# Will this change to a Trainium2 kernel pass its check?

The kernel runs 4 model parts in a row (aimv2, gmlpb, mamba370, rnnt) on the 8 cores of one Trainium2 chip. It is written with Tile and Bass and kept as a source tree under src/, which a build step joins into one file. The check builds it, runs it in the instruction-level simulator with the race detector on, and compares the outputs with a reference. The source before the change passes.

## The change

~~~diff
--- a/src/aimv2/dense.py
+++ b/src/aimv2/dense.py
@@ -79,11 +79,8 @@
         gelued = k.act.n
         for _ in range(2):
             turned = turn.copy(nc.vector, k.dve)
-        gate_up.later_out(k, 1, (k.bank[2], k.bank[4]), sums)
-        k.act.hold(nc.tensor, gelued)
-        sums = gate_up.later(k, 2, (k.bank[6], k.bank[7]))
         last = k.pe.n
-        end = gate_up.later_out(k, 2, (k.bank[6], k.bank[7]), sums)
+        end = gate_up.later_out(k, 1, (k.bank[2], k.bank[4]), sums)
         finished(k, "wposT", turned)
         finished(k, ["bank0", "bank1"], turned, (k.pe, last))
         finished(k, "bank2", (k.dve, end), (k.pe, last))
--- a/src/aimv2/down.py
+++ b/src/aimv2/down.py
@@ -18,16 +18,16 @@
     for f in range(lo, hi):
         for n in range(2):
             k.stream.ready(nc.tensor, f"down{n}{f // 8}")
-            last = nc.tensor.matmul(bank[D * n:D * n + D, :], k["hid"][:, f, ABC:ABC + D], k[f"down{n}{f // 8}"][:, f % 8, :], start=f == 0, stop=f == TILES - 1)
+            last = nc.tensor.matmul(bank[D * n:D * n + D, :], k["hid"][:, f, ABC:ABC + D], k[f"down{n}{f // 8}"][:, f % 8, :], start=f == lo, stop=f == hi - 1)
         if f == hi - 1:
             k.pe(last)
         if f % 2:
             yield
-def release(k):
-    for n in range(2):
-        for j in range(3):
+def release(k, *pieces):
+    for j in pieces:
+        for n in range(2):
             k.stream.release(f"down{n}{j}", k.pe, k.pe.n)
-def rest_out(k, bank, count):
+def rest_out(k, bank, count, name):
     k.pe.hold(k.nc.vector, count)
-    finished(k, "y0_1", (k.dve, k.dve(k.nc.vector.tensor_tensor(k["y0_1"][:], bank[:], k["x1_1"][:], ALU.add))))
+    finished(k, name, (k.dve, k.dve(k.nc.vector.tensor_tensor(k[name][:], bank[:], k["x1_1"][:], ALU.add))))
 
--- a/src/aimv2/gate_up.py
+++ b/src/aimv2/gate_up.py
@@ -4,7 +4,7 @@
 WHOLE = [(6, 2)]
 PART = [(8, 5), (13, 5), (18, 4)]
 GROUPS = AHEAD + WHOLE + PART
-LATER = [(8, 4), (12, 4), (16, 3), (19, 3)]
+LATER = [(8, 4), (12, 5), (17, 5)]
 FIRST, LAST, ALL = (0, ABC), (ABC, D), (0, OWN)
 def _weight(k, which, f):
     if f < 20:
--- a/src/common/outputs.py
+++ b/src/common/outputs.py
@@ -25,15 +25,14 @@
             k.nc.sync.dma_start(out=to, in_=fro)
 def gather_early(k, after):
     with k.tc.issue_after(after.ins):
-        y1, y0 = gather(k, ("y1_all", 768, 512, _tokens(k["y1"], ABC)), ("y0_all", 768, 1024, _tokens(k["y0_0"], ABC)))
-    rest, = gather(k, ("y0_rest", 512, 1024, _last(k["y0_1"])))
-    return y1, y0, rest
-def store_early(k, y1, y0, rest):
+        return gather(k, ("y1_all", 768, 512, _tokens(k["y1"], ABC)), ("y0_all", 768, 1024, _tokens(k["y0_0"], ABC)))
+def store_early(k, y1, y0):
     for lo in (0, 384):
         store(k, k.outs[1][lo:lo + 384, :], y1[lo:lo + 384, :])
     store(k, k.outs[0][0:768, :], y0[:])
+def late(k):
+    rest, = gather(k, ("y0_rest", 512, 1024, _last(k["y0_1"])))
     store(k, k.outs[0][768:1280, :], rest[:])
-def late(k):
     y2, = gather(k, ("y2_all", 512, 1024, _tokens(k["y2"], AB)))
     store(k, k.outs[2], y2[:])
     y3, = gather(k, ("y3_all", 480, 512, _halves(k["y3"])))
--- a/src/gmlpb/dense_out.py
+++ b/src/gmlpb/dense_out.py
@@ -26,22 +26,22 @@
         pe.hold(nc.vector, c)
         added = dve(nc.vector.tensor_tensor(y[:], k.bank[5][0:ABC, :], k["y0_0"][:, 0:512], ALU.add))
         finished(k, "y1", (dve, added))
-        first_sums(k, 1, k.bank[7], 12, 16)
-        rest = Feed(rest_sums(k, k.bank[0], 0, 22))
-        rest.take(5)
+        first_sums(k, 1, k.bank[7], 9, 16)
+        rest = Feed(rest_sums(k, k.bank[0], 0, 10))
+        rest.take(1)
         sent = norm_in(k, added, k.bank[6])
         finished(k, "send4", (dve, sent))
         copied = turned(k, added, k.bank[1])
         finished(k, "y1T", (k.act, copied))
-        rest.take(3)
+        rest.take(2)
         first = first_sums(k, 1, k.bank[7], 16)
         first_out(k, 1, k.bank[7], count=first)
         rest.drain()
         summed = pe.n
-        release(k)
+        release(k, 0)
         last = warm(k, k.bank[4], 1, 64)
         k.pool(nc.gpsimd.memset(k["pre"][:, :, 0:4], 0.0))
-        rest_out(k, k.bank[0], summed)
+        rest_out(k, k.bank[0], summed, "x1_1")
         finished(k, ["bank0", "bank1", "bank5", "bank6", "bank7"], (pe, summed), (dve, dve.n), (k.act, copied))
         finished(k, "bank4", (pe, last))
         behind(k)
--- a/src/gmlpb/spatial.py
+++ b/src/gmlpb/spatial.py
@@ -29,9 +29,9 @@
         for b in range(4):
             finished(k, f"bank{b}", (pe, pe.n), copied[b])
         behind(k)
-        sums = gate_up.later(k, 3, (k.bank[5], k.bank[6]))
-        gate_up.later_out(k, 3, (k.bank[5], k.bank[6]), sums)
+        sums = gate_up.later(k, 2, (k.bank[5], k.bank[6]))
+        gate_up.later_out(k, 2, (k.bank[5], k.bank[6]), sums)
         tap_diagonals(k)
-        last = first_sums(k, 1, k.bank[7], 0, 12)
+        last = first_sums(k, 1, k.bank[7], 0, 9)
         finished(k, "bank7", (pe, last))
 
--- a/src/mamba370/sequence.py
+++ b/src/mamba370/sequence.py
@@ -1,5 +1,6 @@
+from src.aimv2.down import release, rest_sums
 from src.common.lanes import Steps
-from src.common.pe import warm
+from src.common.pe import Feed, warm
 from src.common.section import behind, finished, section
 from src.mamba370 import link, steps
 from src.mamba370.mix import Mix
@@ -90,5 +91,8 @@
         finished(k, "send5_0", s.at["F0"])
         finished(k, "send5_1", s.at["F1"])
         behind(k)
-        warm(k, k.bank[7], 8)
+        s.need(nc.tensor, "behind")
+        Feed(rest_sums(k, bank[0], 10, 22)).drain()
+        release(k, 1, 2)
+        warm(k, k.bank[7], 1)
 
--- a/src/rnnt/last.py
+++ b/src/rnnt/last.py
@@ -1,3 +1,4 @@
+from src.aimv2.down import rest_out
 from src.common.dims import LN_EXP, SIGMOID
 from src.common.pe import Feed
 from src.common.section import behind, finished, section
@@ -39,6 +40,8 @@
         def after(i):
             if i == 0:
                 own.rows_out(k, 0, at["rows0"], k.bank[2])
+            if i == 1:
+                rest_out(k, k.bank[0], None, "y0_1")
             if i == 5:
                 at["added"] = own.add(k, 1, scale, (k.bank[3], k.bank[2]), at["sums"])[1]
             if i == 6:
~~~

## Review

The change splits the down projection of the last tokens into two partial sums, moves one part to sequence.py and its output to last.py, and regroups the gate_up pieces. Which files does src/ hold, so that placement and ordering code can be located?

~~~text
$ wc -l src/*
     1 src/NAME
    78 src/aimv2/attend.py
    87 src/aimv2/attention.py
     8 src/aimv2/config.py
    90 src/aimv2/dense.py
    32 src/aimv2/down.py
    69 src/aimv2/gate_up.py
    31 src/aimv2/loads.py
    44 src/aimv2/norm.py
    48 src/aimv2/plan.py
    61 src/aimv2/project.py
    43 src/aimv2/qkv.py
    40 src/aimv2/scores.py
   206 src/build.py
    19 src/common/arena.py
    42 src/common/consts.py
    10 src/common/dims.py
    22 src/common/exchange.py
    36 src/common/kit.py
    42 src/common/lanes.py
    15 src/common/norms.py
    40 src/common/outputs.py
    40 src/common/pe.py
    27 src/common/section.py
    44 src/common/stream.py
    43 src/common/vectors.py
     2 src/gmlpb/config.py
    74 src/gmlpb/dense_in.py
    47 src/gmlpb/dense_out.py
    33 src/gmlpb/loads.py
    25 src/gmlpb/plan.py
    31 src/gmlpb/position.py
    36 src/gmlpb/spatial.py
    26 src/main.py
     4 src/mamba370/config.py
    33 src/mamba370/link.py
    12 src/mamba370/loads.py
    52 src/mamba370/mix.py
    73 src/mamba370/own.py
    46 src/mamba370/plan.py
    48 src/mamba370/project.py
    93 src/mamba370/sequence.py
    55 src/mamba370/steps.py
    26 src/mamba370/weights.py
     1 src/rnnt/config.py
    19 src/rnnt/drive.py
    50 src/rnnt/last.py
    14 src/rnnt/loads.py
    70 src/rnnt/loop.py
   100 src/rnnt/mlp.py
    23 src/rnnt/plan.py
    40 src/schedule.py
  2251 total
~~~

The file listing gave sequence.py 93 lines. Which banks does the sequence section use in lines 1 to 80?

~~~text
$ cat -n src/mamba370/sequence.py | sed -n '1,80p'
1	from src.common.lanes import Steps
2	from src.common.pe import warm
3	from src.common.section import behind, finished, section
4	from src.mamba370 import link, steps
5	from src.mamba370.mix import Mix
6	from src.mamba370.project import Project, in_order
7	from src.rnnt.loads import biases
8	EXP = "exp_and_others"
9	def sequence(k):
10	    nc, bank = k.nc, k.bank
11	    act, dve = (nc.scalar, k.act), (nc.vector, k.dve)
12	    with section(k, "mamba_sequence"):
13	        s = Steps(k)
14	        p, mix = Project(k, s), Mix(k, s, bank[5:7])
15	        in_order(k, s)
16	        s.need(nc.sync, "in4")
17	        k.stream.issue("mwo11")
18	        rows = biases(k, k.io[0])
19	        p.dense("3", bank[1])
20	        steps.sizes(k, s, bank[7])
21	        p.evac("3", *dve)
22	        p.dense("2", bank[2])
23	        steps.logs(k, s, bank[7])
24	        nc.scalar.preload_act_table_set(EXP)
25	        p.dense("0", bank[0])
26	        p.evac("2", *dve)
27	        steps.softplus(k, s)
28	        steps.run(k, s, bank[7])
29	        p.dense("1", bank[1], "E3")
30	        p.evac("0", *act)
31	        steps.parts(k, s, bank[7])
32	        steps.rows(k, s, bank[7])
33	        p.evac("1", *act)
34	        p.conv("2", bank[3])
35	        steps.rows_out(k, s, bank[7])
36	        p.conv("3", bank[4])
37	        p.tanh("2")
38	        mix.spread(0)
39	        p.silu("2")
40	        mix.spread(1)
41	        p.tanh("3")
42	        mix.cut(0)
43	        p.conv("1", bank[3], "U2")
44	        p.silu("3")
45	        mix.near(0)
46	        mix.cut(1)
47	        p.conv("0", bank[4], "U3")
48	        p.tanh("1")
49	        mix.near(1)
50	        link.links(k, s, [bank[2], bank[0], bank[7]])
51	        p.silu("1")
52	        p.tanh("0")
53	        p.dense("z1", bank[1], "E1")
54	        link.diagonal(k, s)
55	        mix.far(0)
56	        p.silu("0")
57	        link.behind(k, s)
58	        mix.acc = bank[3:5]
59	        mix.spread(2)
60	        mix.skip(0, "U1")
61	        link.turn_values(k, s, bank[7], "behind")
62	        mix.far(1)
63	        mix.cut(2)
64	        mix.join(0)
65	        mix.spread(3)
66	        mix.skip(1, "U0")
67	        p.dense("z0", bank[2], "behind")
68	        k.stream.release("wf", k.pe, k.pe.n)
69	        p.tanh("z1")
70	        link.values(k, s, bank[7])
71	        mix.near(2)
72	        mix.product(0)
73	        mix.cut(3)
74	        mix.join(1)
75	        mix.far(2)
76	        mix.product(1)
77	        p.silu("z1")
78	        p.tanh("z0")
79	        mix.near(3)
80	        mix.join(2)
~~~

The file listing gave last.py 50 lines. At which point does the new rest_out run, and which banks does last.py pass?

~~~text
$ cat -n src/rnnt/last.py | sed -n '1,50p'
1	from src.common.dims import LN_EXP, SIGMOID
2	from src.common.pe import Feed
3	from src.common.section import behind, finished, section
4	from src.mamba370 import own
5	from src.rnnt import loop, mlp
6	from src.rnnt.drive import drive
7	def last(k):
8	    nc = k.nc
9	    with section(k, "last"):
10	        nc.scalar.preload_act_table_set(LN_EXP)
11	        gained, squared = own.gains_out(k)
12	        k.dve.hold(nc.gpsimd, gained[1])
13	        padded = k.pool(nc.gpsimd.memset(k["trC"][:], 0.0))
14	        state = loop.first(k, k.bank[5])
15	        first = Feed(own.w_out(k, 0, gained, (k.bank[2], k.bank[7])))
16	        first.take(4)
17	        scale = own.sums(k, squared[1], k.bank[1])
18	        nc.scalar.preload_act_table_set(SIGMOID)
19	        first.drain()
20	        ready = own.add(k, 0, scale, (k.bank[2], k.bank[7]), k.pe.n)
21	        loop.early(k, state)
22	        driven = drive(k, ready)
23	        k.pool.hold(nc.vector, padded)
24	        rest = Feed(own.w_out(k, 1, gained, (k.bank[3], k.bank[2])))
25	        at = {}
26	        def between(i):
27	            if i == 0:
28	                at["rows0"] = own.rows(k, 0, ready[1], k.bank[2])
29	                k.pe.hold(nc.sync)
30	                k.stream.issue("rdn1")
31	            if i > 0:
32	                rest.take(2)
33	            if i == 4:
34	                at["sums"] = k.pe.n
35	            if i == 6:
36	                at["rows1"] = own.rows(k, 1, at["added"], k.bank[5])
37	            if i == 8:
38	                mlp.early(k, k.dve.n)
39	        def after(i):
40	            if i == 0:
41	                own.rows_out(k, 0, at["rows0"], k.bank[2])
42	            if i == 5:
43	                at["added"] = own.add(k, 1, scale, (k.bank[3], k.bank[2]), at["sums"])[1]
44	            if i == 6:
45	                own.rows_out(k, 1, at["rows1"], k.bank[5])
46	        end = loop.loop(k, driven, between, after)
47	        nc.scalar.preload_act_table_set(LN_EXP)
48	        end = mlp.mlp(k, end)
49	        finished(k, "y3", (k.dve, end))
50	        behind(k)
~~~

The file listing gave schedule.py 40 lines. In which order do the sections run, and which slots do the loads take?

~~~text
$ cat -n src/schedule.py | sed -n '1,40p'
1	from src.aimv2 import loads as aimv2_loads
2	from src.aimv2.attention import attention
3	from src.aimv2.dense import dense
4	from src.common import exchange, outputs
5	from src.common.dims import ABC
6	from src.gmlpb import loads as gmlpb_loads
7	from src.gmlpb.dense_out import dense_out
8	from src.gmlpb.spatial import spatial
9	from src.mamba370 import loads as mamba_loads
10	from src.mamba370.sequence import sequence
11	from src.rnnt.last import last
12	from src.rnnt import loads as rnnt_loads
13	LOADS = [*gmlpb_loads.POSITION, *aimv2_loads.FIRST, *mamba_loads.W_IN, *aimv2_loads.DOWN[0], *gmlpb_loads.W_IN, *aimv2_loads.DOWN[1][:2],
14	         *gmlpb_loads.W_OUT, aimv2_loads.DOWN[1][2], *rnnt_loads.GATES, *mamba_loads.W_OUT[0], *mamba_loads.W_OUT[1], *rnnt_loads.DENSE]
15	SLOT = [*range(14), 1,
16	        0, 2, 3,
17	        4, 5, 6,
18	        7, 0, 2,
19	        8, 9,
20	        10, 11, 12,
21	        7, 0, 2, 10,
22	        13, 1, 11, 4,
23	        5, 6, 8, 9, 12]
24	def run(k):
25	    attention(k)
26	    turn = "R e S t -> S e R t"
27	    exchange.send(k, (k["recv1a"][:], k["send1a"][:], turn), (k["recv1b"][:], k["send1b"][:], turn))
28	    dense(k)
29	    exchange.send(k, (k["recv2"][0:ABC], k["gvn"][:].rearrange("p (s f) -> p s f", s=8), "R t S f -> S t R f"))
30	    spatial(k)
31	    exchange.send(k, *[(k[f"recv3_{q}"][:], k[f"send3_{q}"][:], "R f S t -> S f R t") for q in range(2)])
32	    dense_out(k)
33	    exchange.send(k, (k["recv4"][:], k["send4"][:], "R p q l -> S p R q l"))
34	    arrived = k.nc.gpsimd.tensor_copy(k["ghalf"][0:1, 0:1], k["recv4"][0:1, 0, 0, 0:1])
35	    early = outputs.gather_early(k, arrived)
36	    sequence(k)
37	    outputs.store_early(k, *early)
38	    exchange.send(k, *[(k[f"recv5_{f}"][:], k[f"send5_{f}"][:], "R p S l -> S p R l") for f in range(2)])
39	    last(k)
40	    outputs.late(k)
~~~

The file listing gave aimv2/plan.py 48 lines. Which addresses does the plan give to the aimv2 tensors?

~~~text
$ cat -n src/aimv2/plan.py | sed -n '1,48p'
1	from src.aimv2.config import DIM, T, TILES
2	from src.common.arena import CONST, EXTRA, RECV
3	from src.common.arena import WORK as W
4	from src.common.dims import ABC, BF16, D, F32, OWN
5	XN, PT = 4, 8
6	PLAN = {
7	    "hT": (W, [128, 8, T], BF16),
8	    "wqkv": (W + 20480, [128, 3, 8, 128], BF16),
9	    "qT": (W + 26624, [128, T], BF16),
10	    "kT": (W + 29184, [128, T], BF16),
11	    "v": (W + 31744, [128, 10, 132], BF16),
12	    "garows": (W + 34400, [128, 8], BF16),
13	    "ga": (W + 34400 + 256, [128, 8], F32),
14	    "stats1": (W + 34688, [128, 2, 16], F32),
15	    "junk": (W + 34816, [128, DIM], BF16),
16	    "squares": (W + 31744, [128, DIM], BF16),
17	    **{f"xn{i}": (W + 36864 + 2048 * i, [128, DIM], BF16) for i in range(XN)},
18	    **{f"xt{i}": (W + 45056 + 2048 * i, [128, DIM], BF16) for i in range(TILES)},
19	    **{f"pT{i}": (W + 38912 + 1024 * i, [128, 512], BF16) for i in range(PT)},
20	    "diag": (W + 47104, [128, 4, 128], BF16),
21	    "nmb0": (W + 48128, [128, 512], BF16),
22	    "nmb1": (W + 49152, [128, 512], BF16),
23	    "mixn": (W + 50176, [128, 4, 128], BF16),
24	    "send1a": (RECV + 14848, [128, 8, ABC], BF16),
25	    "send1b": (EXTRA + 6144, [128, 8, D], BF16),
26	    "mx": (CONST + 5216, [128, 10, 4], F32),
27	    "nm": (CONST + 5376, [128, 10], F32),
28	    "rinv": (CONST + 5440, [128, 12], F32),
29	    "recv1a": (RECV, [128, 8, ABC], BF16),
30	    "recv1b": (RECV + 1536, [128, 8, D], BF16),
31	    "x1_0": (W, [ABC, DIM], F32),
32	    "x1_1": (W + 4096, [128, 512], F32),
33	    "h2_0": (W + 6144, [ABC, DIM], BF16),
34	    "h2_1": (W + 8192, [128, 512], BF16),
35	    "h2T": (W + 9216, [128, 8, OWN], BF16),
36	    "y0_0": (W + 12352, [ABC, DIM], BF16),
37	    "y0_1": (W + 14400, [128, 512], BF16),
38	    "stats2": (W + 15424, [128, 16], F32),
39	    "hid": (W + 32768, [128, 22, OWN], BF16),
40	    "sg0": (W + 39808, [128, 3, OWN], BF16),
41	    "sg1": (W + 40768, [128, 3, OWN], BF16),
42	    "dth": (W + 15488, [128, 5, D], BF16),
43	    "dpart": (W + 55968, [128, 5, D], F32),
44	    "xo_0": (W + 59136, [ABC, DIM], BF16),
45	    "xo_1": (W + 61184, [128, 512], BF16),
46	    "gm_0": (W + 62208, [ABC, DIM], BF16),
47	    "gm_1": (W + 64256, [128, 512], BF16),
48	}
~~~

The aimv2 plan showed x1_1 at W+4096, y0_1 at W+14400 and hid at W+32768, so hazard one is that a mamba or rnnt tile lies over hid, x1_1 or y0_1 while the moved code runs. Where does the mamba plan put its tiles?

~~~text
$ cat -n src/mamba370/plan.py | sed -n '1,46p'
1	from src.common.arena import EXTRA, RECV
2	from src.common.arena import WORK as W
3	from src.common.dims import AB, BF16, CORES, F32
4	from src.mamba370.config import DIM, T
5	PLAN = {
6	    "dtap": (W + 41728, [128, 16, 128], BF16),
7	    "dskip": (W + 45824, [128, 2, 128], BF16),
8	    "hn": (W + 16896, [AB, 512], BF16),
9	    "mjunk": (W + 17920, [AB, 512], BF16),
10	    "send4": (W + 18944, [128, 4, AB], BF16),
11	    "mstats": (W + 64896, [128, 8], F32),
12	    "recv4": (RECV + 8704, [128, CORES, 4, AB], BF16),
13	    "mhT": (W + 20448, [128, 4, T], BF16),
14	    "pre": (W + 24544, [128, 4, 516], BF16),
15	    "u": (W + 28672, [128, 4, T], BF16),
16	    "zs": (W + 9728, [128, 2, T], BF16),
17	    **{n: (EXTRA + 64 * i, [128, 4, 4], F32) for i, n in enumerate(("xb", "ab", "da", "runp"))},
18	    "parts": (EXTRA + 256, [128, 4, 12], BF16),
19	    "runt": (EXTRA + 384, [128, 4, 4], F32),
20	    "run3": (W + 47872, [12, T], BF16),
21	    "runc": (W + 51968, [128, 4, 4], F32),
22	    "dtc": (W + 52032, [128, 4, 4], F32),
23	    "vd": (W + 52096, [128, 4, 4, 64], BF16),
24	    "gt": (W + 54144, [128, 1280], BF16),
25	    "fd0": (W + 56704, [128, 1280], BF16),
26	    "fd1": (W + 16896, [128, 1280], BF16),
27	    "lt0": (W + 59264, [128, 1280], BF16),
28	    "lt1": (W + 61824, [128, 1280], BF16),
29	    "dg0": (W + 6144, [128, 4, 128], F32),
30	    "dg1": (W + 49920, [128, 4, 128], F32),
31	    "th0": (W, [128, T], BF16),
32	    "th1": (W + 1024, [128, T], BF16),
33	    "th2": (W + 2048, [128, T], BF16),
34	    "th3": (W + 3072, [128, T], BF16),
35	    "send5_0": (EXTRA + 6144, [128, CORES, AB], BF16),
36	    "send5_1": (EXTRA + 7168, [128, CORES, AB], BF16),
37	    "recv5_0": (RECV + 12800, [128, CORES, AB], BF16),
38	    "recv5_1": (RECV + 13824, [128, CORES, AB], BF16),
39	    "mg": (W + 24576, [128, 2, CORES, AB], BF16),
40	    "sq": (W + 26624, [128, 2, CORES, AB], BF16),
41	    "y2": (W + 22528, [AB, DIM], BF16),
42	    "y1T": (W + 19712, [128, 4, AB], BF16),
43	    "mrs": (W + 28672, [128, AB], F32),
44	    "mpart": (W + 28928, [128, 4, AB], F32),
45	    **{f"y2T{n}": (W + 29952 + 512 * n, [128, 4, AB], BF16) for n in range(2)},
46	}
~~~

Hazard two is that an rnnt tile lies over x1_1 or y0_1 in the last section, where rest_out now reads x1_1 and writes y0_1. Where does the rnnt plan put its tiles?

~~~text
$ cat -n src/rnnt/plan.py | sed -n '1,23p'
1	from src.common.arena import EXTRA
2	from src.common.arena import WORK as W
3	from src.common.dims import A, BF16, F32, SEQ
4	PLAN = {
5	    "drive_r": (W + 42272, [128, 4, A], BF16),
6	    "drive_z": (W + 42752, [128, 4, A], BF16),
7	    "drive_n": (W + 43232, [128, 4, A], F32),
8	    "h0T": (W + 44192, [128, 4, SEQ], BF16),
9	    **{n: (W + 44256 + 96 * i, [128, 4, SEQ], F32) for i, n in enumerate(("state0", "state1", "rg", "zg", "ng", "rn", "rn2", "gap", "part"))},
10	    "trC": (W + 53536, [128, 4, 64], BF16),
11	    "bmd": (EXTRA + 4352, [128, 128], BF16),
12	    "x3": (W + 54048, [128, 4, 64], F32),
13	    "rxb": (W + 55072, [128, 4, 64], BF16),
14	    "rhT": (W + 55584, [128, 4, 64], BF16),
15	    "rtmp": (W + 56096, [128, 4, 64], F32),
16	    "rhid": (W + 57120, [128, 16, 64], BF16),
17	    "y3": (W + 59168, [128, 2, 128], BF16),
18	    "xlo": (W + 59680, [128, 4, 64], BF16),
19	    "xc": (W + 60192, [128, 4, 64], F32),
20	    "xg": (W + 61216, [128, 4, 64], F32),
21	    "xsq": (W + 62240, [128, 4, 64], BF16),
22	    "xrs": (W + 62752, [128, 64], F32),
23	}
~~~

The plans show th3 of mamba ending at W+4096 if T is 512 and dg0 starting at W+6144, on either side of x1_1, while u stands before hid at W+32768. The moved sum leaves a live value in bank 0 from the end of sequence until rest_out in last. Which lines in src/rnnt name a PSUM bank?

~~~text
$ grep -rnE 'bank\[|banks|bank\b.*(for|Ring)' src/rnnt
src/rnnt/drive.py:10:        out = k.bank[bank][:, 0:4 * A].rearrange("p (t a) -> p t a", t=4)
src/rnnt/last.py:14:        state = loop.first(k, k.bank[5])
src/rnnt/last.py:15:        first = Feed(own.w_out(k, 0, gained, (k.bank[2], k.bank[7])))
src/rnnt/last.py:17:        scale = own.sums(k, squared[1], k.bank[1])
src/rnnt/last.py:20:        ready = own.add(k, 0, scale, (k.bank[2], k.bank[7]), k.pe.n)
src/rnnt/last.py:24:        rest = Feed(own.w_out(k, 1, gained, (k.bank[3], k.bank[2])))
src/rnnt/last.py:28:                at["rows0"] = own.rows(k, 0, ready[1], k.bank[2])
src/rnnt/last.py:36:                at["rows1"] = own.rows(k, 1, at["added"], k.bank[5])
src/rnnt/last.py:41:                own.rows_out(k, 0, at["rows0"], k.bank[2])
src/rnnt/last.py:43:                at["added"] = own.add(k, 1, scale, (k.bank[3], k.bank[2]), at["sums"])[1]
src/rnnt/last.py:45:                own.rows_out(k, 1, at["rows1"], k.bank[5])
src/rnnt/loop.py:6:    return bank[:, 0:4 * SEQ].rearrange("p (t b) -> p t b", t=4)
src/rnnt/loop.py:10:    out = _sums(k.bank[bank])
src/rnnt/loop.py:16:    return mm(k, _sums(k.bank[bank]), k["ident"][:], _slot(k[f"drive_{name}"], i), start)
src/rnnt/loop.py:26:    return {bank: _back(k, bank, gate, k["h0T"], True) for bank, gate in BACK if bank != N}
src/rnnt/loop.py:47:        read[R] = act(nc.scalar.activation(rg[:], _sums(k.bank[R]), ACT.Sigmoid))
src/rnnt/loop.py:50:        dve(nc.vector.tensor_tensor(rn[:], rg[:], _sums(k.bank[N]), ALU.mult))
src/rnnt/loop.py:56:        read[Z] = act(nc.scalar.activation(zg[:], _sums(k.bank[Z]), ACT.Sigmoid))
src/rnnt/mlp.py:8:    return k.bank[7][:, 0:256].rearrange("p (j t) -> p j t", j=4)
src/rnnt/mlp.py:23:    warm(k, k.bank[3], 1)
src/rnnt/mlp.py:29:        last = nc.tensor.matmul(k.bank[1][:, 0:64], k["ones"][:], k["rxb"][:, j, :], start=j == 0, stop=j == 3)
src/rnnt/mlp.py:31:    warm(k, k.bank[3], 2)
src/rnnt/mlp.py:34:    c = dve(nc.vector.scalar_tensor_tensor(k["xc"][:], wide(k.bank[1][:, 0:64]), -1 / 512, k["x3"][:], ALU.mult, ALU.add))
src/rnnt/mlp.py:43:        last = nc.tensor.matmul(k.bank[0][:, 0:64], k["ones"][:], k["xsq"][:, j, :], start=j == 0, stop=j == 3)
src/rnnt/mlp.py:45:    act.hold(nc.vector, rstd(k, k["xrs"][:], k.bank[0][:, 0:64], [(pe, c)], 1 / 512))
src/rnnt/mlp.py:50:                mm(k, k.bank[6][32 * j:32 * j + 32, 128 * h:128 * h + 128], k[part][:, j, HALF * h:HALF * h + 32], k["ident"][:], n == h == 0)
src/rnnt/mlp.py:51:    warm(k, k.bank[3], 2)
src/rnnt/mlp.py:64:        bank = k.bank[2 + g]
src/rnnt/mlp.py:69:                last = nc.tensor.matmul(bank[:, 64 * i:64 * i + 64], k[f"rup{f // 8}"][:, kt, 128 * (f % 8):128 * (f % 8) + 128], k["rhT"][:, kt], start=kt == 0, stop=kt == 3)
src/rnnt/mlp.py:75:            dve(nc.vector.tensor_tensor(k["rtmp"][:], bank[:, 0:256].rearrange("p (i t) -> p i t", i=4), bias[:, 4 * g:4 * g + 4].unsqueeze(2).to_broadcast([128, 4, 64]), ALU.add))
src/rnnt/mlp.py:81:                last = nc.scalar.activation(out[:, i], bank[:, 64 * i:64 * i + 64], ACT.Relu, bias=bias[:, 4 * g + i:4 * g + i + 1])
src/rnnt/mlp.py:85:    nc, pe, dve, bank = k.nc, k.pe, k.dve, k.bank[6]
src/rnnt/mlp.py:91:                last = mm(k, bank[32 * j:32 * j + 32, 128 * h:128 * h + 128], k["rhid"][:, f, HALF * h:HALF * h + 32], k[f"rdn{f // 8}"][:, f % 8, 128 * j:128 * j + 128],
src/rnnt/mlp.py:97:    return dve(nc.vector.tensor_tensor(k["y3"][:], bank[:, 0:256].rearrange("p (h f) -> p h f", h=2), k["bmd"][:].unsqueeze(1).to_broadcast([128, 2, 128]), ALU.add))
~~~

The bank uses that link makes between line 50 of sequence.py and the behind mark decide whether bank 0 is free at the moved sum. What does link.py read from bank 0 and what does the behind step mark?

~~~text
$ cat -n src/mamba370/link.py | sed -n '1,33p'
1	from src.common.dims import ALU, BF16
2	from src.mamba370.config import BEHIND, BLOCKS, T
3	def links(k, s, banks):
4	    nc = k.nc
5	    s.places = ((banks[0], 0), (banks[1], 0), (banks[2], 0), (banks[1], 384))
6	    s.need(nc.tensor, "U2", "U3")
7	    for a, (bank, at) in enumerate(s.places):
8	        t0 = 128 * a
9	        s.mark(f"L{a}", k.pe, nc.tensor.matmul(bank[:, at:at + T - t0], k["u"][:, 2, t0:t0 + 128], k["u"][:, 3, t0:T], start=True, stop=True))
10	def diagonal(k, s):
11	    s.need(k.nc.vector, "L3")
12	    for a, (bank, at) in enumerate(s.places):
13	        last = k.nc.vector.tensor_tensor(k["gt"][:, 128 * a:128 * a + 128], bank[:, at:at + 128], k["causal"][:], ALU.mult)
14	    s.mark("diagonal", k.dve, last)
15	def behind(k, s):
16	    s.need(k.nc.scalar, "diagonal")
17	    for a in range(3):
18	        bank, at = s.places[a]
19	        lo, n = BEHIND[a]
20	        last = k.nc.scalar.copy(k["gt"][:, BLOCKS + lo:BLOCKS + lo + n], bank[:, at + 128:at + 128 + n])
21	    s.mark("behind", k.act, last)
22	def turn_values(k, s, bank, *after):
23	    nc, ps = k.nc, bank[:].bitcast(BF16)
24	    s.need(nc.tensor, "U0", "U1", *after)
25	    for r in range(4):
26	        for f in range(2):
27	            last = nc.tensor.transpose(ps[:, 256 * r + 128 * f:256 * r + 128 * f + 128], k["u"][:, f, 128 * r:128 * r + 128], k["ident"][:])
28	    s.mark("V", k.pe, last)
29	def values(k, s, bank):
30	    nc = k.nc
31	    s.need(nc.vector, "V", "dtc")
32	    dt = k["dtc"][:].rearrange("p r h -> p (r h)").unsqueeze(2).to_broadcast([128, 16, 64])
33	    s.mark("vd", k.dve, nc.vector.tensor_tensor(k["vd"][:].rearrange("p r h e -> p (r h) e"), bank[:].bitcast(BF16).rearrange("p (g e) -> p g e", e=64), dt, ALU.mult))
~~~

The link lines showed that the behind mark on act waits for the diagonal mark on dve, and together they read banks 2, 0 and 7. Which bank numbers do R, Z and N have in the rnnt loop, and does bank 0 appear there while it holds the moved sum?

~~~text
$ cat -n src/rnnt/loop.py | sed -n '1,70p'
1	from src.common.dims import ACT, ALU, SEQ, STEPS
2	from src.common.pe import flip, mm
3	R, N, Z = 4, 1, 6
4	BACK = ((R, 0), (N, 2), (Z, 1))
5	def _sums(bank):
6	    return bank[:, 0:4 * SEQ].rearrange("p (t b) -> p t b", t=4)
7	def _slot(t, i):
8	    return t[:, :, SEQ * i:SEQ * i + SEQ]
9	def _back(k, bank, gate, state, fresh):
10	    out = _sums(k.bank[bank])
11	    for t in range(4):
12	        for kt in range(4):
13	            last = mm(k, out[:, t], k[f"rback{kt // 2}"][:, kt % 2, gate, 128 * t:128 * t + 128], state[:, kt, :], fresh and t == kt == 0, kt == 3)
14	    return k.pe(last)
15	def _drive(k, bank, name, i, start=True):
16	    return mm(k, _sums(k.bank[bank]), k["ident"][:], _slot(k[f"drive_{name}"], i), start)
17	def first(k, bank):
18	    nc, dve = k.nc, k.dve
19	    view, c = flip(k, bank, k["h0"][:], SEQ, 4)
20	    k.pe.hold(nc.vector, c)
21	    dve(nc.vector.tensor_copy(k["h0T"][:], view))
22	    return dve(nc.vector.tensor_copy(k["state0"][:], view))
23	def early(k, ready):
24	    k.dve.hold(k.nc.tensor, ready)
25	    k.stream.ready(k.nc.tensor, "rback0", "rback1")
26	    return {bank: _back(k, bank, gate, k["h0T"], True) for bank, gate in BACK if bank != N}
27	def loop(k, driven, between, after):
28	    nc, pe, act, dve = k.nc, k.pe, k.act, k.dve
29	    rg, zg, ng, rn, rn2, gap, part = (k[n] for n in ("rg", "zg", "ng", "rn", "rn2", "gap", "part"))
30	    read, moved = {}, 0
31	    for i in range(STEPS):
32	        old, new = k[f"state{i % 2}"], k[f"state{1 - i % 2}"]
33	        state = _slot(k["trC"], i - 1) if i else k["h0T"]
34	        done = {}
35	        for bank, gate in BACK:
36	            name = {R: "r", Z: "z"}.get(bank)
37	            if name and i:
38	                act.hold(nc.tensor, read[bank])
39	                _drive(k, bank, name, i)
40	            dve.hold(nc.tensor, moved)
41	            if name and not i:
42	                dve.hold(nc.tensor, driven[name])
43	                done[bank] = pe(_drive(k, bank, name, 0, False))
44	            else:
45	                done[bank] = _back(k, bank, gate, state, not name)
46	        pe.hold(nc.scalar, done[R])
47	        read[R] = act(nc.scalar.activation(rg[:], _sums(k.bank[R]), ACT.Sigmoid))
48	        act.hold(nc.vector, read[R])
49	        pe.hold(nc.vector, done[N])
50	        dve(nc.vector.tensor_tensor(rn[:], rg[:], _sums(k.bank[N]), ALU.mult))
51	        dve.hold(nc.vector)
52	        c = dve(nc.vector.tensor_tensor(rn2[:], rn[:], _slot(k["drive_n"], i), ALU.add))
53	        dve.hold(nc.scalar, c)
54	        c = act(nc.scalar.activation(ng[:], rn2[:], ACT.Tanh))
55	        pe.hold(nc.scalar, done[Z])
56	        read[Z] = act(nc.scalar.activation(zg[:], _sums(k.bank[Z]), ACT.Sigmoid))
57	        act.hold(nc.vector, c)
58	        dve(nc.vector.tensor_tensor(gap[:], old[:], ng[:], ALU.subtract))
59	        act.hold(nc.vector, read[Z])
60	        dve.hold(nc.vector)
61	        dve(nc.vector.tensor_tensor(part[:], zg[:], gap[:], ALU.mult))
62	        dve.hold(nc.vector)
63	        moved = dve(nc.vector.tensor_tensor(_slot(k["trC"], i), ng[:], part[:], ALU.add))
64	        if i + 1 < STEPS:
65	            dve(nc.vector.tensor_tensor(new[:], ng[:], part[:], ALU.add))
66	        between(i)
67	        after(i)
68	    for h in range(2):
69	        k.stream.release(f"rback{h}", pe, pe.n)
70	    return moved
~~~

The grep showed drive.py line 10 taking a view of a bank by number, and last.py calls drive before the loop and so before rest_out. Which bank numbers does drive use?

~~~text
$ cat -n src/rnnt/drive.py | sed -n '1,19p'
1	from src.common.dims import A, ALU
2	from src.common.pe import mm
3	from src.common.vectors import column
4	GATES = (("r", 0, 3), ("n", 2, 5), ("z", 1, 7))
5	def drive(k, ready):
6	    nc, pe, dve, xT = k.nc, k.pe, k.dve, k["y2T0"]
7	    k.stream.ready(nc.tensor, "rin0", "rin1")
8	    bias, done = column(k, "rnnt_b_in", 12), {}
9	    for name, gate, bank in GATES:
10	        out = k.bank[bank][:, 0:4 * A].rearrange("p (t a) -> p t a", t=4)
11	        for t in range(4):
12	            for kt in range(4):
13	                dve.hold(nc.tensor, ready[kt // 2])
14	                last = mm(k, out[:, t], k[f"rin{kt // 2}"][:, kt % 2, gate, 128 * t:128 * t + 128], xT[:, kt, 0:A], kt == 0, kt == 3)
15	        pe.hold(nc.vector, pe(last))
16	        done[name] = dve(nc.vector.tensor_tensor(k[f"drive_{name}"][:], out, bias[:, 4 * gate:4 * gate + 4].unsqueeze(2).to_broadcast([128, 4, A]), ALU.add))
17	    for h in range(2):
18	        k.stream.release(f"rin{h}", pe, pe.n)
19	    return done
~~~

Mix reads and writes PSUM late in sequence and could touch bank 0. Which banks does mix.py use after the behind mark?

~~~text
$ cat -n src/mamba370/mix.py | sed -n '1,52p'
1	from src.common.dims import ACT, ALU
2	from src.mamba370.config import BEHIND, BLOCKS, HEAD
3	from src.mamba370.project import cores, time
4	class Mix:
5	    def __init__(self, k, s, banks):
6	        self.k, self.s, self.banks, self.acc = k, s, banks, None
7	    def spread(self, h):
8	        k, s = self.k, self.s
9	        s.need(k.nc.tensor, "rows", *([f"X{h - 2}"] if h > 1 else []))
10	        s.mark(f"S{h}", k.pe, k.nc.tensor.matmul(self.banks[h % 2][:], k["heads"][:, h:h + 1].to_broadcast([12, 128]), k["run3"][:], start=True, stop=True))
11	    def cut(self, h):
12	        k, s = self.k, self.s
13	        s.need(k.nc.vector, f"S{h}", "columns", *([f"D{h - 2}"] if h > 1 else []))
14	        bank = self.banks[h % 2][:].rearrange("p (a t) -> p a t", a=4)
15	        s.mark(f"M{h}", k.dve, k.nc.vector.tensor_tensor(k[f"dg{h % 2}"][:], bank, k["runt"][:, :, h].unsqueeze(2).to_broadcast([128, 4, 128]), ALU.min))
16	    def near(self, h):
17	        k, s, rc = self.k, self.s, self.k["runc"]
18	        s.need(k.nc.scalar, f"M{h}", "columns", *([f"J{h - 2}"] if h > 1 else []))
19	        for a in range(4):
20	            last = k.nc.scalar.activation(k[f"fd{h % 2}"][:, 128 * a:128 * a + 128], k[f"dg{h % 2}"][:, a, :], ACT.Exp, bias=rc[:, a, h:h + 1])
21	        s.mark(f"D{h}", k.act, last)
22	    def far(self, h):
23	        k, s, rc = self.k, self.s, self.k["runc"]
24	        s.need(k.nc.scalar, f"M{h}")
25	        for a, (lo, cols) in enumerate(BEHIND):
26	            last = k.nc.scalar.activation(k[f"fd{h % 2}"][:, BLOCKS + lo:BLOCKS + lo + cols], self.banks[h % 2][:, 128 * a + 128:512], ACT.Exp, bias=rc[:, a, h:h + 1])
27	        s.mark(f"X{h}", k.act, last)
28	    def join(self, h):
29	        k, s = self.k, self.s
30	        s.need(k.nc.vector, f"X{h}", "diagonal", "behind", *([f"R{h - 2}"] if h > 1 else []))
31	        s.mark(f"J{h}", k.dve, k.nc.vector.tensor_tensor(k[f"lt{h % 2}"][:], k[f"fd{h % 2}"][:], k["gt"][:], ALU.mult))
32	    def skip(self, f, *after):
33	        k, s = self.k, self.s
34	        s.need(k.nc.tensor, f"U{f}", *after)
35	        s.mark(f"K{f}", k.pe, k.nc.tensor.matmul(self.acc[f][:], k["dskip"][:, f, :], k["u"][:, f, :], start=True, stop=False, skip_group_check=True))
36	    def product(self, h):
37	        k, s, nc, i = self.k, self.s, self.k.nc, h % 2
38	        out = self.acc[h // 2][HEAD * i:HEAD * i + HEAD, :]
39	        s.need(nc.tensor, f"J{h}", "vd")
40	        for a in range(4):
41	            last = nc.tensor.matmul(out[:, 128 * a:128 * a + 128], k["vd"][:, a, h, :], k[f"lt{i}"][:, 128 * a:128 * a + 128], start=False, stop=a == 3, skip_group_check=True)
42	            if a < 3:
43	                lo, cols = BEHIND[a]
44	                last = nc.tensor.matmul(out[:, 128 * a + 128:512], k["vd"][:, a, h, :], k[f"lt{i}"][:, BLOCKS + lo:BLOCKS + lo + cols], start=False, stop=False, skip_group_check=True)
45	        s.mark(f"R{h}", k.pe, last)
46	    def finish(self, f):
47	        k, s = self.k, self.s
48	        send = k[f"send5_{f}"][:].rearrange("p c l -> p (c l)")
49	        s.need(k.nc.vector, f"R{2 * f}", f"R{2 * f + 1}", f"Uz{f}")
50	        for out, mix, gate in zip(cores(send), time(self.acc[f][:]), cores(k["zs"][:, f, :])):
51	            last = k.nc.vector.tensor_tensor(out, mix, gate, ALU.mult)
52	        s.mark(f"F{f}", k.dve, last)
~~~

The sequence lines showed mix with banks 5, 6 and acc 3, 4 after behind, and the loop and drive lines showed banks 1, 3, 4, 5, 6 and 7; the grep showed no rnnt line before mlp.py line 43 that takes bank 0. Nothing read makes a hazard fire. Does the check on the changed kernel agree?

## Verdict

1. Change: the last-token down sum is split at tile 10. Part one is added to x1_1 in dense_out; part two fills bank 0 at the end of sequence and is added in last. The four later groups become three.
2. Memory: x1_1 is W+4096 to W+6144, between th3 (from W+3072) and dg0 (from W+6144). u starts at W+28672, below hid at W+32768; dtap starts at W+41728. rnnt tiles start at W+42272. dth and dpart are already planned for five tiles. No overlap was found in the plans read.
3. link.py line 16 makes behind wait for diagonal, and tensor already waits for behind since line 61 of sequence.py. mix uses banks 3 to 6.
4. Bank 0 in last: loop has 4, 1, 6, drive has 3, 5, 7, and last.py passes 1, 2, 3, 5, 7. mlp.py line 43 comes after rest_out. This was the heaviest risk; own.py was not read, so its inside and the wait before mlp line 43 stay open but likely sound.
5. Slots: mwo11 likely takes slot 4 of down00, which release(k, 0) still frees. Pieces 1 and 2 are freed in sequence before rdn1 is issued in last.
6. Values: starts and stops follow each part, and x1_1 is F32. gather of y0_rest in late likely waits for y0_1; exchange.py was not read.

Forecast: passes.

## The check

~~~text
tile_stack_aimv2_gmlpb_mamba370_rnnt.py: 49 modules, 2097 lines
Relative error of output 0 in the simulator: 3.362e-03
Relative error of output 1 in the simulator: 5.368e-03
Relative error of output 2 in the simulator: 7.170e-03
Relative error of output 3 in the simulator: 8.425e-03
1 passed
~~~

## What the pass rests on

The check agreed: all four outputs passed, output 0 with a relative error of 3.362e-03. Bank 0 still holds the links products of link.py line 9 when the second partial sum starts at tile 10. Does the accumulation flag that clears it at tile lo carry the result?

The flag start=f == lo in rest_sums makes the matmuls of tile 10 overwrite bank 0 in sequence, for both halves of the partitions. Without it the call with lo 10 never starts an accumulation, so the second partial sum should be added to the mamba links products that link.py line 9 left in bank 0. rest_out should then add that foreign content to y0_1, and the last 512 rows of output 0 should be wrong. The call with lo 0 in dense_out keeps its start.

~~~diff
--- a/src/aimv2/down.py
+++ b/src/aimv2/down.py
@@ -18,7 +18,7 @@
     for f in range(lo, hi):
         for n in range(2):
             k.stream.ready(nc.tensor, f"down{n}{f // 8}")
-            last = nc.tensor.matmul(bank[D * n:D * n + D, :], k["hid"][:, f, ABC:ABC + D], k[f"down{n}{f // 8}"][:, f % 8, :], start=f == lo, stop=f == hi - 1)
+            last = nc.tensor.matmul(bank[D * n:D * n + D, :], k["hid"][:, f, ABC:ABC + D], k[f"down{n}{f // 8}"][:, f % 8, :], start=f == 0, stop=f == hi - 1)
         if f == hi - 1:
             k.pe(last)
         if f % 2:
~~~

Wrong values are likely: the kernel should build and run without a race report, and the comparison should fail on output 0 with a relative error far above 3.362e-03, while outputs 1, 2 and 3 should keep their errors.

~~~text
tile_stack_aimv2_gmlpb_mamba370_rnnt.py: 49 modules, 2097 lines
E   concourse.bass_interp.WorkerFailure: Worker process crashed during simulation: 1 (exit code 1), 2 (exit code 1), 3 (exit code 1), 4 (exit code 1), 5 (exit code 1), 6 (exit code 1), 7 (exit code 1), 8 (exit code 1)
E   Worker 1 raised RuntimeError: I-3834: start=False matmul into bank0 outside an open accumulation group in that PSUM bank (none started, already stopped, or the data belongs to another group): missing start=True?
E   caused by RuntimeError: in instruction I-3834: OpDebugInfo(OpDebugInfoData { op_name: None, tensorizer_id: None, filename: Some("tile_stack_aimv2_gmlpb_mamba370_rnnt.py"), lineno: Some(876), bass_funcname: Some("aimv2_down__rest_sums"), kernel_name: Some("test_tile_stack_aimv2_gmlpb_mamba370_rnnt:timed_kernel"), 
E   (The other workers' errors are in this exception's `raised`, and on stderr.)
1 failed
~~~

## Why

The changed kernel passed on all four outputs. In src/aimv2/down.py, rest_sums sets start=True at the first tile of each call, so the second partial sum in src/mamba370/sequence.py opens its own group in bank 0, where link.py line 9 had put products; x1_1 carries the first partial sum to rest_out in last. The try with start=f == 0 bears this out; the runs do not isolate the behind wait, the slot releases or the placement of x1_1. That try's forecast slipped in supposing that the sum would be added to the links products: the simulator raised RuntimeError at I-3834, a start=False matmul into bank0 outside an open accumulation group, before any comparison. In these runs, rest_sums held where each call's first tile carried start=True and failed where the call from tile 10 lacked it.

Read before the verdict: src/mamba370/sequence.py:1-80, src/rnnt/last.py:1-50, src/schedule.py:1-40, src/aimv2/plan.py:1-48, src/mamba370/plan.py:1-46, src/rnnt/plan.py:1-23, src/mamba370/link.py:1-33, src/rnnt/loop.py:1-70, src/rnnt/drive.py:1-19, src/mamba370/mix.py:1-52.
